# Will this change to a Trainium2 kernel pass its check?

The kernel runs 3 model parts in a row (pythia1b, helium, granmoe) on the 8 cores of one Trainium2 chip. It is written with Tile and Bass and kept as a source tree under src/, which a build step joins into one file. The check builds it, runs it in the instruction-level simulator with the race detector on, and compares the outputs with a reference. The source before the change passes.

## The change

~~~diff
--- a/src/common/exchange.py
+++ b/src/common/exchange.py
@@ -31,17 +31,6 @@
             else:
                 masks = (get_cc_xor_peer_info(arm.logical + r, r).peer_dma_mask for r in range(1, CORES))
                 self.cc.wait_inc(sem, 2 * sum(mask.bit_count() for mask in masks), acquire=[t[:]])
-    def probe(self, order):
-        base = self.slot
-        self.slot += 7
-        for arm in self.k.tc.SwitchCoreId([ENG.Pool], n=ARMS):
-            rank = arm.logical % CORES
-            if rank:
-                peer = get_cc_xor_peer_info(arm.logical, rank)
-                self.cc.remote_sem_update(self.cc.sems[base + rank - 1], pid=peer.peer_pid, routing_id=peer.peer_routing_id, dma_engine_mask=peer.peer_dma_mask)
-            else:
-                for r in order:
-                    self.cc.wait_inc(self.cc.sems[base + r - 1], get_cc_xor_peer_info(arm.logical + r, r).peer_dma_mask.bit_count(), block_collective=True)
     def at_home(self, *engines):
         for arm in self.k.tc.SwitchCoreId(engines, n=ARMS):
             if arm.logical % CORES == 0:
--- a/src/common/setup.py
+++ b/src/common/setup.py
@@ -3,11 +3,11 @@
 from src.common.vectors import FIRST, SECOND, Vectors
 def place(k):
     place = k.arena.place
-    k.ident = place("const", 0, "ident", [P, P], BF, (0, 10))
-    k.ones = place("const", 256, "ones", [P, P], BF, (0, 10))
+    k.ident = place("const", 0, "ident", [P, P], BF, (0, 11))
+    k.ones = place("const", 256, "ones", [P, P], BF, (0, 11))
     k.mask = place("const", 512, "mask", [96, 192], BF, (0, 3))
     k.swap = place("const", 896, "swap", [64, 64], BF, (0, 2))
-    k.eps = place("const", 2272, "eps", [P, 2], F32, (0, 10))
+    k.eps = place("const", 2272, "eps", [P, 2], F32, (0, 11))
     k.vectors = [Vectors(k, 1024, FIRST, "a"), Vectors(k, 2304, SECOND, "b")]
 def early(k):
     nc = k.nc
--- a/src/common/vectors.py
+++ b/src/common/vectors.py
@@ -11,7 +11,7 @@
         self.quad = names is FIRST
         shape = [self.count // 4, 4 * P] if self.quad else [self.count, P]
         self.rows = place("part" if self.quad else "const", 0 if self.quad else at, "rows_" + set_name, shape, BF, (0, 1))
-        self.cols = place("const", at + 256, "cols_" + set_name, [P, self.count], F32, (0, 10))
+        self.cols = place("const", at + 256, "cols_" + set_name, [P, self.count], F32, (0, 11))
         self.first, row = {}, 0
         for name, n in names:
             self.first[name] = row
--- a/src/granmoe/plan.py
+++ b/src/granmoe/plan.py
@@ -3,29 +3,29 @@
 class Plan:
     def __init__(self, k):
         a = k.arena.place
-        self.w_q = a("tail", 0, "g_w_q", [P, K, P], BF, (0, 9))
-        self.w_kv = a("tail", 2048, "g_w_kv", [P, K, P], BF, (0, 9))
-        self.rot = a("tail", 4096, "g_rot", [P, 3, P], BF, (0, 9))
+        self.w_q = a("tail", 0, "g_w_q", [P, K, P], BF, (0, 10))
+        self.w_kv = a("tail", 2048, "g_w_kv", [P, K, P], BF, (0, 10))
+        self.rot = a("tail", 4096, "g_rot", [P, 3, P], BF, (0, 10))
         self.sel = a("hid", 0, "g_sel", [P, 2, P], BF, (0, 2))
         self.swp = a("hid", 512, "g_swp", [P, 2, P], BF, (0, 2))
         self.angles = a("hid", 1024, "g_angles", [P, 2, 32], BF, (0, 2))
-        self.w_o = a("mlp", 36864, "g_w_o", [P, 2, 1024], BF, (7, 9))
-        self.keys = [a("hm", 3072 * j, f"g_keys{j}", [P, 24, 64], BF, (7, 8)) for j in range(3)]
-        self.v = [a("early", 40960 + 3072 * j, f"g_v{j}", [P, 24, 64], BF, (8, 9)) for j in range(3)]
-        self.kt = a("early", 0, "g_kt", [P, PAIRS, KEYS], BF, (8, 9))
-        self.y1 = a("early", 14336, "g_y1", [P, K, ROWS], BF, (9, 10))
-        self.sq = a("early", 14720, "g_sq", [P, K, ROWS], BF, (9, 9))
-        self.h = a("early", 15104, "g_h", [P, K, ROWS], BF, (9, 9))
-        self.root = a("early", 15488, "g_root", [P, ROWS], F32, (9, 9))
-        self.qkv = a("early", 15584, "g_qkv", [P, 2, ROWS], BF, (9, 9))
-        self.qb = a("early", 15680, "g_qb", [P, PAIRS * 52], BF, (9, 9))
-        self.vn = a("early", 16928, "g_vn", [ROWS, 64], BF, (9, 9))
-        self.p = a("early", 17056, "g_p", [48, KEYS], BF, (9, 9))
-        self.pt = a("early", 17728, "g_pt", [P, 3, 48], BF, (9, 9))
-        self.mix = a("early", 18016, "g_mix", [P, 2, ROWS], BF, (9, 9))
-        self.y2 = a("early", 18112, "g_y2", [P, K, ROWS], BF, (10, 10))
-        self.rows = a("early", 18496, "g_rows", [ROWS, 1024], BF, (10, 10))
-        self.soft = a("early", 20544, "g_soft", [48, 4], F32, (9, 9))
-        self.part = a("small", 11904, "g_part", [P, 192], BF, (9, 10))
-        self.recv = a("small", 3072, "g_recv", [P, 8, 192], BF, (0, 10))
+        self.w_o = a("mlp", 36864, "g_w_o", [P, 2, 1024], BF, (8, 10))
+        self.keys = [a("hm", 3072 * j, f"g_keys{j}", [P, 24, 64], BF, (8, 9)) for j in range(3)]
+        self.v = [a("early", 40960 + 3072 * j, f"g_v{j}", [P, 24, 64], BF, (9, 10)) for j in range(3)]
+        self.kt = a("early", 0, "g_kt", [P, PAIRS, KEYS], BF, (9, 10))
+        self.y1 = a("early", 14336, "g_y1", [P, K, ROWS], BF, (10, 11))
+        self.sq = a("early", 14720, "g_sq", [P, K, ROWS], BF, (10, 10))
+        self.h = a("early", 15104, "g_h", [P, K, ROWS], BF, (10, 10))
+        self.root = a("early", 15488, "g_root", [P, ROWS], F32, (10, 10))
+        self.qkv = a("early", 15584, "g_qkv", [P, 2, ROWS], BF, (10, 10))
+        self.qb = a("early", 15680, "g_qb", [P, PAIRS * 52], BF, (10, 10))
+        self.vn = a("early", 16928, "g_vn", [ROWS, 64], BF, (10, 10))
+        self.p = a("early", 17056, "g_p", [48, KEYS], BF, (10, 10))
+        self.pt = a("early", 17728, "g_pt", [P, 3, 48], BF, (10, 10))
+        self.mix = a("early", 18016, "g_mix", [P, 2, ROWS], BF, (10, 10))
+        self.y2 = a("early", 18112, "g_y2", [P, K, ROWS], BF, (11, 11))
+        self.rows = a("early", 18496, "g_rows", [ROWS, 1024], BF, (11, 11))
+        self.soft = a("early", 20544, "g_soft", [48, 4], F32, (10, 10))
+        self.part = a("small", 11904, "g_part", [P, 192], BF, (10, 11))
+        self.recv = a("small", 3072, "g_recv", [P, 8, 192], BF, (0, 11))
 
--- a/src/helium/plan.py
+++ b/src/helium/plan.py
@@ -3,20 +3,20 @@
 class Plan:
     def __init__(self, k):
         a = k.arena.place
-        self.w_gate = [a("early", at, f"w_gate{i}", [P, K, PARTS[i][1]], BF, (3, 7)) for i, at in enumerate((0, 32768))]
-        self.w_up = [a("early", at, f"h_w_up{i}", [P, K, PARTS[i][1]], BF, (3, 7)) for i, at in enumerate((16384, 44544))]
-        self.w_down = [a("mlp", 8192 * (1 + i), f"h_w_down{i}", [P, 2, 2048], BF, (7, 8)) for i in range(3)]
-        self.w_down.append(a("mlp", 32768, "h_w_down3", [P, 1, 2048], BF, (7, 8)))
-        self.g = [a("early", 56320 + 768 * i, f"g{i}", [P, ROWS], F32, (7, 7)) for i in range(2)]
-        self.u = [a("early", 57856 + 768 * i, f"u{i}", [P, ROWS], F32, (7, 7)) for i in range(2)]
-        self.root = a("early", 59392, "root", [P, ROWS], F32, (7, 7))
-        self.sq = [a("hm", 9216 + 1536 * i, f"sq{i}", [P, 4, ROWS], BF, (7, 7)) for i in range(2)]
-        self.h = [a("part", 6144 + 3072 * j, f"h{j}", [P, 8, ROWS], BF, (7, 7)) for j in range(2)]
-        self.hid = [a("hid", 384 * f, f"h_hid{f}", [P, ROWS], BF, (7, 8)) for f in range(len(FF))]
-        self.part = a("part", 6144, "h_part", [P, 16, ROWS], BF, (8, 9))
-        self.recv = a("att", 5376, "h_recv", [P, 8, 2, ROWS], BF, (5, 10))
-        self.last = a("small", 11520, "last_part", [P, 8, 24], BF, (8, 9))
-        self.last_recv = a("small", 0, "last_recv", [P, 8, 8, 24], BF, (0, 9))
-        self.own = [a("small", 7680 + 384 * j, f"h_own{j}", [P, ROWS], BF, (9, 10)) for j in range(2)]
-        self.rows = a("early", 24576, "h_rows", [96, 2, 8, 256], BF, (9, 10))
+        self.w_gate = [a("early", at, f"w_gate{i}", [P, K, PARTS[i][1]], BF, (3, 8)) for i, at in enumerate((0, 32768))]
+        self.w_up = [a("early", at, f"h_w_up{i}", [P, K, PARTS[i][1]], BF, (3, 8)) for i, at in enumerate((16384, 44544))]
+        self.w_down = [a("mlp", 8192 * (1 + i), f"h_w_down{i}", [P, 2, 2048], BF, (8, 9)) for i in range(3)]
+        self.w_down.append(a("mlp", 32768, "h_w_down3", [P, 1, 2048], BF, (8, 9)))
+        self.g = [a("early", 56320 + 768 * i, f"g{i}", [P, ROWS], F32, (8, 8)) for i in range(2)]
+        self.u = [a("early", 57856 + 768 * i, f"u{i}", [P, ROWS], F32, (8, 8)) for i in range(2)]
+        self.root = a("early", 59392, "root", [P, ROWS], F32, (8, 8))
+        self.sq = [a("hm", 9216 + 1536 * i, f"sq{i}", [P, 4, ROWS], BF, (8, 8)) for i in range(2)]
+        self.h = [a("part", 6144 + 3072 * j, f"h{j}", [P, 8, ROWS], BF, (8, 8)) for j in range(2)]
+        self.hid = [a("hid", 384 * f, f"h_hid{f}", [P, ROWS], BF, (8, 9)) for f in range(len(FF))]
+        self.part = a("part", 6144, "h_part", [P, 16, ROWS], BF, (9, 10))
+        self.recv = a("att", 5376, "h_recv", [P, 8, 2, ROWS], BF, (5, 11))
+        self.last = a("small", 11520, "last_part", [P, 8, 24], BF, (9, 10))
+        self.last_recv = a("small", 0, "last_recv", [P, 8, 8, 24], BF, (0, 10))
+        self.own = [a("small", 7680 + 384 * j, f"h_own{j}", [P, ROWS], BF, (10, 11)) for j in range(2)]
+        self.rows = a("early", 24576, "h_rows", [96, 2, 8, 256], BF, (10, 11))
 
--- a/src/pythia1b/down.py
+++ b/src/pythia1b/down.py
@@ -11,6 +11,7 @@
     engine = nc.scalar if d // 2 % 2 else nc.vector
     there = evacuate.copy(k, engine, bank, done, p.part[half][d % 2][:, d // 2, :], bank.f[:, 0:HALF])
     s.frees(there, p.part[half][d % 2])
+    k.mark["down"] = there
     return done
 def tiles(k, s, half, which):
     p = k.py
--- a/src/pythia1b/plan.py
+++ b/src/pythia1b/plan.py
@@ -10,16 +10,16 @@
         self.xt = a("early", 36864, "xt", [P, K, ROWS], BF, (1, 2))
         self.ha = a("early", 49152, "ha", [P, K, ROWS], BF, (1, 2))
         self.hm = a("hm", 0, "hm", [P, K, ROWS], BF, (1, 6))
-        self.w_o = a("mlp", 0, "w_o", [P, 2, 2048], BF, (0, 9))
+        self.w_o = a("mlp", 0, "w_o", [P, 2, 2048], BF, (0, 10))
         self.w_up = [a("mlp", 8192 * (1 + i), f"w_up{i}", [P, 4, 1024], BF, (0, 6)) for i in range(4)]
-        self.w_down = [a("mlp", 8192 * (5 + i), f"w_down{i}", [P, 2, 2048], BF, (0, 9)) for i in range(4)]
+        self.w_down = [a("mlp", 8192 * (5 + i), f"w_down{i}", [P, 2, 2048], BF, (0, 10)) for i in range(4)]
         self.stats = a("att", 5376, "stats", [P, 3, 4, 6], F32, (1, 1))
         self.mv = a("att", 5664, "mv", [P, 3, 5], F32, (1, 1))
         self.soft = a("const", 1536, "soft", [Q, 4, 4], F32, (3, 4))
-        self.bias = a("const", 1600, "bias_od", [P, 2], F32, (0, 10))
+        self.bias = a("const", 1600, "bias_od", [P, 2], F32, (0, 11))
         self.xc = a("att", 0, "xc", [P, 3, 256], BF, (1, 6))
         self.angles = [a("att", 1536 + 384 * i, f"angles{i}", [P, 3, 64], BF, (0, 1)) for i in range(2)]
-        self.xct = a("att", 2304, "xct", [P, 2, ROWS], BF, (0, 10))
+        self.xct = a("att", 2304, "xct", [P, 2, ROWS], BF, (0, 11))
         self.cos = a("att", 3840, "cos", [64, ROWS], BF, (0, 2))
         self.sin = a("att", 4608, "sin", [64, ROWS], BF, (0, 2))
         self.k = a("att", 5376, "k", [P, 2, ROWS], BF, (2, 4))
@@ -28,12 +28,12 @@
         self.turn = a("att", 9984, "turn", [64, 2, ROWS], F32, (2, 2))
         self.p = [a("att", 9984 + 768 * i, f"p{i}", [Q, ROWS], BF, (3, 4)) for i in range(4)]
         self.pt = [a("att", 3840, "pt_early", [P, 2, HALF], BF, (4, 4)), a("att", 13056, "pt_late", [P, 3, HALF], BF, (4, 4))]
-        self.mix = [a("att", 1536, "mix_early", [P, 2, HALF], BF, (4, 9)), a("att", 4608, "mix_late", [P, 2, HALF], BF, (4, 5))]
-        self.hid = [[a("hid", 3072 * (1 - h) + 384 * f, f"hid{h}{f}", [P, HALF], BF, (4, 5) if h else (6, 9)) for f in range(FF_TILES)] for h in range(2)]
-        self.part = [[a("part", 3072 * j, f"part{h}{j}", [P, 8, HALF], BF, (5, 6) if h else (9, 10)) for j in range(2)] for h in range(2)]
+        self.mix = [a("att", 1536, "mix_early", [P, 2, HALF], BF, (4, 10)), a("att", 4608, "mix_late", [P, 2, HALF], BF, (4, 5))]
+        self.hid = [[a("hid", 3072 * (1 - h) + 384 * f, f"hid{h}{f}", [P, HALF], BF, (4, 5) if h else (6, 10)) for f in range(FF_TILES)] for h in range(2)]
+        self.part = [[a("part", 3072 * j, f"part{h}{j}", [P, 8, HALF], BF, (5, 6) if h else (7, 11)) for j in range(2)] for h in range(2)]
         self.recv = [None, [a("late", 3072 * j, f"recv1{j}", [P, 8, HALF], BF, (0, 6)) for j in range(2)]]
-        self.recv[0] = [a("late", 3072 * j, f"recv0{j}", [P, 8, HALF], BF, (7, 10)) for j in range(2)]
-        self.y = [a("late", 6144 + 3072 * j, f"y{j}", [P, 8, HALF], BF, (0, 9)) for j in range(2)]
-        self.own = [[a("small", 6144 + 768 * (1 - h) + 384 * j, f"own{h}{j}", [P, HALF], BF, (5, 10)) for j in range(2)] for h in range(2)]
-        self.rows = [a("early", (32768, 50176)[h], f"rows{h}", [Q, 2, 8, 256], BF, (9, 10)) for h in range(2)]
+        self.recv[0] = [a("att", 11520, "recv00", [P, 8, HALF], BF, (5, 11)), a("late", 3072, "recv01", [P, 8, HALF], BF, (8, 11))]
+        self.y = [a("late", 6144 + 3072 * j, f"y{j}", [P, 8, HALF], BF, (0, 10)) for j in range(2)]
+        self.own = [[a("small", 6144 + 768 * (1 - h) + 384 * j, f"own{h}{j}", [P, HALF], BF, (5, 11)) for j in range(2)] for h in range(2)]
+        self.rows = [a("early", (32768, 50176)[h], f"rows{h}", [Q, 2, 8, 256], BF, (10, 11)) for h in range(2)]
 
--- a/src/schedule.py
+++ b/src/schedule.py
@@ -18,7 +18,7 @@
     k.py, k.he, k.gr = PythiaPlan(k), HeliumPlan(k), GranmoePlan(k)
     targets = [*k.py.recv[LATE], *k.py.recv[EARLY], *k.py.y, k.he.last_recv, k.he.recv, k.gr.recv, k.he.rows, *k.py.rows]
     with tc.manual_schedule():
-        k.x = Exchange(k, [t[:] for t in targets], 28)
+        k.x = Exchange(k, [t[:] for t in targets], 14)
         first_rows(k)
         attention_and_late_rows(k)
         late_exchange(k)
@@ -63,32 +63,29 @@
 def late_exchange(k):
     p = k.py
     with Section(k) as s:
-        up.tiles(k, s, EARLY, (0, 1, 2))
+        up.tiles(k, s, EARLY, range(8))
         fold.tile(k, s, LATE, 0)
     k.x.gather_tiles(p.y[0][:], p.own[LATE][0][:])
     with Section(k) as s:
         fold.tile(k, s, LATE, 1)
     k.x.gather_tiles(p.y[1][:], p.own[LATE][1][:])
     with Section(k) as s:
-        up.tiles(k, s, EARLY, (3, 4))
-        wait(k.nc.sync, k.mark["hid", EARLY, 4])
+        down.tiles(k, s, EARLY, EVEN[:3])
+        wait(k.nc.sync, k.mark["down"])
         k.stream.run(s, helium_load.gate_up(k, 1))
-        up.tiles(k, s, EARLY, (5, 6, 7))
+        k.stream.run(s, helium_load.down(k))
+        down.tiles(k, s, EARLY, EVEN[3:])
         k.nc.scalar.preload_act_table(ACT.Sqrt)
+    k.x.scatter_parts(p.recv[EARLY][0][:], p.part[EARLY][0][:])
 def helium(k):
     with Section(k) as s:
         gains = helium_norm.gains(k, s)
         gate.emit(k, s, gains, helium_norm.squares(k, s), range(4))
-        wait(k.nc.gpsimd, k.mark["g", 1])
-    k.x.probe((7, 6, 5, 4, 3, 2, 1))
     with Section(k) as s:
         gate.emit(k, s, None, None, range(4, 7))
         keys.pad(k, s)
-        k.stream.run(s, helium_load.down(k))
-        wait(k.nc.gpsimd, *k.stream.last)
         k.stream.run(s, granmoe_load.cache(k, "k"))
         k.stream.run(s, granmoe_load.projections(k))
-    k.x.probe((7, 6, 5, 4, 3, 2, 1))
     with Section(k) as s:
         k.stream.run(s, granmoe_load.cache(k, "v"))
         k.stream.run(s, granmoe_load.output(k))
@@ -100,9 +97,6 @@
     k.x.send(k.he.recv[:], k.he.part[:], rearrange="R p (S a) t -> S p R a t")
 def granmoe(k):
     p = k.py
-    with Section(k) as s:
-        down.tiles(k, s, EARLY, EVEN)
-    k.x.scatter_parts(p.recv[EARLY][0][:], p.part[EARLY][0][:])
     with Section(k) as s:
         keys.pairs(k, s, range(12))
         down.tiles(k, s, EARLY, ODD[:3])
~~~

## Review

The diff deletes probe from Exchange, lowers its count from 28 to 14 and moves scatter_parts of part[EARLY][0] ahead of the helium sections. This look opens src/common/exchange.py, the file of the first hunk: how are semaphores taken from the slot counter, and what do scatter_parts, gather_tiles and send wait for?

~~~text
$ cat -n src/common/exchange.py | sed -n '1,75p'
1	from concourse.replica_groups import get_cc_xor_peer_info
2	from src.common.names import CORES, ENG
3	ALL = [list(range(CORES))]
4	ARMS = 128
5	class Exchange:
6	    def __init__(self, k, targets, slots):
7	        self.k = k
8	        self.guard = k.tc.collective(replica_groups=ALL, shared_outs=targets, sems=slots)
9	        self.cc = self.guard.__enter__()
10	        self.slot = 0
11	    def close(self):
12	        self.guard.__exit__(None, None, None)
13	    def send(self, dst, src, **pattern):
14	        sem = self.cc.sems[self.slot]
15	        self.slot += 1
16	        inc = self.cc.remote_dma_broadcast_einops(dst, src, remote_sem=sem, **pattern)
17	        self.cc.wait_inc(sem, inc, acquire=[dst])
18	    def scatter_parts(self, dst, src):
19	        self.send(dst, src, rearrange="R p S t -> S p R t")
20	    def gather_tiles(self, dst, src):
21	        self.send(dst, src, repeat="R p t -> S p R t")
22	    def send_home(self, t):
23	        sem = self.cc.sems[self.slot]
24	        self.slot += 1
25	        for arm in self.k.tc.SwitchCoreId([ENG.Pool], n=ARMS):
26	            rank = arm.logical % CORES
27	            if rank:
28	                peer = get_cc_xor_peer_info(arm.logical, rank)
29	                for h in range(2):
30	                    self.cc.remote_dma(t[:, h, rank], t[:, h, 0], remote_sem=sem, pid=peer.peer_pid, routing_id=peer.peer_routing_id, dma_engine_mask=peer.peer_dma_mask)
31	            else:
32	                masks = (get_cc_xor_peer_info(arm.logical + r, r).peer_dma_mask for r in range(1, CORES))
33	                self.cc.wait_inc(sem, 2 * sum(mask.bit_count() for mask in masks), acquire=[t[:]])
34	    def probe(self, order):
35	        base = self.slot
36	        self.slot += 7
37	        for arm in self.k.tc.SwitchCoreId([ENG.Pool], n=ARMS):
38	            rank = arm.logical % CORES
39	            if rank:
40	                peer = get_cc_xor_peer_info(arm.logical, rank)
41	                self.cc.remote_sem_update(self.cc.sems[base + rank - 1], pid=peer.peer_pid, routing_id=peer.peer_routing_id, dma_engine_mask=peer.peer_dma_mask)
42	            else:
43	                for r in order:
44	                    self.cc.wait_inc(self.cc.sems[base + r - 1], get_cc_xor_peer_info(arm.logical + r, r).peer_dma_mask.bit_count(), block_collective=True)
45	    def at_home(self, *engines):
46	        for arm in self.k.tc.SwitchCoreId(engines, n=ARMS):
47	            if arm.logical % CORES == 0:
48	                yield
~~~

Lines 13-17 show send taking one semaphore and calling wait_inc with acquire on dst, so ordinary sends use one slot each; probe took seven slots, and two probes account for the fall from 28 to 14. This look opens src/schedule.py, a hunk of the diff: in what order do the steps, sends and waits run, and how many slots remain used?

~~~text
$ cat -n src/schedule.py | sed -n '1,80p'
1	from src.common import rows, setup
2	from src.common.exchange import Exchange
3	from src.common.kernel import Kernel
4	from src.common.names import ACT, ENG
5	from src.common.order import Section, wait
6	from src.granmoe import keys, load as granmoe_load, mix as granmoe_mix, norm as granmoe_norm, output, project as granmoe_project
7	from src.granmoe import rotation, scores as granmoe_scores
8	from src.granmoe.plan import Plan as GranmoePlan
9	from src.helium import down as helium_down, fold as helium_fold, gate, load as helium_load, norm as helium_norm
10	from src.helium.plan import Plan as HeliumPlan
11	from src.pythia1b import down, fold, load, mix, norm, project, scores, tables, up
12	from src.pythia1b.config import EARLY, LATE
13	from src.pythia1b.plan import Plan as PythiaPlan
14	EVEN, ODD = range(0, 16, 2), range(1, 16, 2)
15	def run(tc, ins, outs):
16	    k = Kernel(tc, ins, outs)
17	    setup.place(k)
18	    k.py, k.he, k.gr = PythiaPlan(k), HeliumPlan(k), GranmoePlan(k)
19	    targets = [*k.py.recv[LATE], *k.py.recv[EARLY], *k.py.y, k.he.last_recv, k.he.recv, k.gr.recv, k.he.rows, *k.py.rows]
20	    with tc.manual_schedule():
21	        k.x = Exchange(k, [t[:] for t in targets], 28)
22	        first_rows(k)
23	        attention_and_late_rows(k)
24	        late_exchange(k)
25	        helium(k)
26	        granmoe(k)
27	        ends(k)
28	        k.x.close()
29	    k.arena.close()
30	def first_rows(k):
31	    weights = load.weights(k)
32	    setup.early(k)
33	    with Section(k) as s:
34	        load.rows(k, s)
35	        k.stream.batch(s, k.small[0], k.vectors[0].loads(), k.nc.scalar)
36	        k.stream.batch(s, k.small[1], k.vectors[1].loads() + load.angles(k) + granmoe_load.angles(k), k.nc.sync)
37	        k.stream.run(s, weights)
38	        norm.emit(k, s)
39	    load.residual(k)
40	    project.emit(k)
41	    rotation.emit(k)
42	def attention_and_late_rows(k):
43	    p = k.py
44	    with Section(k) as s:
45	        k.stream.run(s, helium_load.gate_up(k, 0))
46	        scores.emit(k, s)
47	        up.tiles(k, s, LATE, (0, 1, 2))
48	        mix.turn(k, s, LATE)
49	        up.tiles(k, s, LATE, (3,))
50	        mix.values(k, s, LATE)
51	        up.tiles(k, s, LATE, (4,))
52	        mix.turn(k, s, EARLY)
53	        up.tiles(k, s, LATE, (5,))
54	        mix.values(k, s, EARLY)
55	        up.tiles(k, s, LATE, (6, 7))
56	        s.frees(k.mark["scores"], p.q, p.k)
57	    with Section(k) as s:
58	        tables.residual(k, s)
59	    for j, which in enumerate((EVEN, ODD)):
60	        with Section(k) as s:
61	            down.tiles(k, s, LATE, which)
62	        k.x.scatter_parts(p.recv[LATE][j][:], p.part[LATE][j][:])
63	def late_exchange(k):
64	    p = k.py
65	    with Section(k) as s:
66	        up.tiles(k, s, EARLY, (0, 1, 2))
67	        fold.tile(k, s, LATE, 0)
68	    k.x.gather_tiles(p.y[0][:], p.own[LATE][0][:])
69	    with Section(k) as s:
70	        fold.tile(k, s, LATE, 1)
71	    k.x.gather_tiles(p.y[1][:], p.own[LATE][1][:])
72	    with Section(k) as s:
73	        up.tiles(k, s, EARLY, (3, 4))
74	        wait(k.nc.sync, k.mark["hid", EARLY, 4])
75	        k.stream.run(s, helium_load.gate_up(k, 1))
76	        up.tiles(k, s, EARLY, (5, 6, 7))
77	        k.nc.scalar.preload_act_table(ACT.Sqrt)
78	def helium(k):
79	    with Section(k) as s:
80	        gains = helium_norm.gains(k, s)
~~~

Up to line 80 four sends run, two scatters at line 62 and two gathers at lines 68 and 71; the rest was cut off. This look reads the remaining lines of src/schedule.py: which sends follow, in which section are they issued, and do their slots add up to no more than 14?

~~~text
$ cat -n src/schedule.py | sed -n '78,150p'
78	def helium(k):
79	    with Section(k) as s:
80	        gains = helium_norm.gains(k, s)
81	        gate.emit(k, s, gains, helium_norm.squares(k, s), range(4))
82	        wait(k.nc.gpsimd, k.mark["g", 1])
83	    k.x.probe((7, 6, 5, 4, 3, 2, 1))
84	    with Section(k) as s:
85	        gate.emit(k, s, None, None, range(4, 7))
86	        keys.pad(k, s)
87	        k.stream.run(s, helium_load.down(k))
88	        wait(k.nc.gpsimd, *k.stream.last)
89	        k.stream.run(s, granmoe_load.cache(k, "k"))
90	        k.stream.run(s, granmoe_load.projections(k))
91	    k.x.probe((7, 6, 5, 4, 3, 2, 1))
92	    with Section(k) as s:
93	        k.stream.run(s, granmoe_load.cache(k, "v"))
94	        k.stream.run(s, granmoe_load.output(k))
95	        helium_down.tiles(k, s, range(8))
96	    k.x.send(k.he.last_recv[:], k.he.last[:], repeat="R p d t -> S p R d t")
97	    with Section(k) as s:
98	        helium_down.tiles(k, s, range(8, 16))
99	        output.zeros(k, s)
100	    k.x.send(k.he.recv[:], k.he.part[:], rearrange="R p (S a) t -> S p R a t")
101	def granmoe(k):
102	    p = k.py
103	    with Section(k) as s:
104	        down.tiles(k, s, EARLY, EVEN)
105	    k.x.scatter_parts(p.recv[EARLY][0][:], p.part[EARLY][0][:])
106	    with Section(k) as s:
107	        keys.pairs(k, s, range(12))
108	        down.tiles(k, s, EARLY, ODD[:3])
109	        h, squared = granmoe_norm.rows(k, s)
110	        rows.turn(k, s, p.own[LATE], p.rows[LATE])
111	        down.tiles(k, s, EARLY, ODD[3:4])
112	        root = granmoe_norm.root(k, s, squared)
113	        there = granmoe_project.emit(k, s, h, root)
114	        down.tiles(k, s, EARLY, ODD[4:5])
115	        new = granmoe_project.turn(k, s, there)
116	        down.tiles(k, s, EARLY, ODD[5:6])
117	        there = granmoe_scores.emit(k, s)
118	        down.tiles(k, s, EARLY, ODD[6:8])
119	    k.x.scatter_parts(p.recv[EARLY][1][:], p.part[EARLY][1][:])
120	    k.x.send_home(p.rows[LATE])
121	    rows.store(k, [ENG.SP], [(k.nc.sync, p.rows[LATE], k.outs[0], 192)])
122	    with Section(k) as s:
123	        there = granmoe_mix.turn(k, s, there)
124	        there = granmoe_mix.values(k, s, there, new)
125	        output.project(k, s, there)
126	    k.x.send(k.gr.recv[:], k.gr.part[:], repeat="R p n -> S p R n")
127	    with Section(k) as s:
128	        marks = [helium_fold.tile(k, s, j) for j in range(2)]
129	        rows.turn(k, s, k.he.own, k.he.rows, *marks)
130	    k.x.send_home(k.he.rows)
131	def ends(k):
132	    p = k.py
133	    with Section(k) as s:
134	        fold.tile(k, s, EARLY, 0)
135	    with Section(k) as s:
136	        there = fold.tile(k, s, EARLY, 1)
137	        rows.turn(k, s, p.own[EARLY], p.rows[EARLY], there)
138	    k.x.send_home(p.rows[EARLY])
139	    with Section(k) as s:
140	        output.finish(k, s)
141	    k.nc.scalar.dma_start(out=k.outs[2][:, :], in_=k.gr.rows[:])
142	    rows.store(k, [ENG.SP, ENG.Activation], [(k.nc.sync, k.he.rows, k.outs[1], 0), (k.nc.scalar, p.rows[EARLY], k.outs[0], 0)])
~~~

Lines 62-138 hold nine sends and three send_home calls, so 12 slots fit in 14. Open hazards: h_w_down loads over w_up bytes, part[EARLY][0] over part[LATE][0] bytes, recv00 at att 11520, and core order without probes. This look follows Section and wait, imported from src/common/order.py at line 5: what do they order, and for which engine?

~~~text
$ cat -n src/common/order.py | sed -n '1,70p'
1	class Count:
2	    def __init__(self, tc, name):
3	        self.name, self.sem = name, tc.alloc_semaphore(name)
4	        self.n = 0
5	        self.entry = 0
6	        self.seen = {}
7	    def up(self, inst, after=None, by=1):
8	        if after is not None and after[1] > after[0].entry:
9	            inst.wait_op(after[0].sem, after[1] - after[0].entry, "sem-ge")
10	        inst.then_inc(self.sem, by)
11	        self.n += by
12	        return self, self.n
13	def wait(engine, *marks):
14	    for mark in marks:
15	        if mark is None:
16	            continue
17	        count, value = mark
18	        if value > count.entry and value > count.seen.get(engine, 0):
19	            engine.wait_ge(count.sem, value - count.entry)
20	            count.seen[engine] = value
21	class Section:
22	    def __init__(self, k):
23	        self.k, self.done, self.last, self.constants = k, {}, {}, {}
24	    def __enter__(self):
25	        for count in self.k.counts:
26	            count.entry = count.n
27	            count.seen = {}
28	        self.guard = self.k.tc.tile_critical(done=self.done)
29	        self.guard.__enter__()
30	        self.banks = {}
31	        self.k.section = self
32	        return self
33	    def frees(self, mark, *tensors):
34	        count, value = mark
35	        assert value > count.entry, "a mark from before this section"
36	        for t in tensors:
37	            before = self.last.get((t.name, count.name))
38	            self.last[t.name, count.name] = (count, max(value, before[1] if before else 0), t)
39	    def __exit__(self, *exc):
40	        if exc[0] is None:
41	            for bank in self.banks.values():
42	                if bank.free is not None and bank.free[1] > bank.free[0].entry:
43	                    self.frees(bank.free, bank.tensor)
44	            for count, value, t in self.last.values():
45	                self.done.setdefault((count.sem, value - count.entry), []).append(t[:])
46	            for count in self.k.counts:
47	                if count.n > count.entry:
48	                    self.done.setdefault((count.sem, count.n - count.entry), [])
49	            if self.done:
50	                self.done[next(iter(self.done))].extend(t[:] for t in self.constants.values())
51	            self.k.section = None
52	        return self.guard.__exit__(*exc)
~~~

The wait added in late_exchange names k.nc.sync alone, while stream.run issues both loads. This look greps the names stream, arena and mark: where are the stream's queues, the arena's regions and the marks set?

~~~text
$ grep -rnE 'class (Stream|Arena)|\.mark\b|stream\.last|Arena\(|Stream\(|SIZES|\.at_home\(|"late":|"att"[:,] ?[0-9]+[,)}]' src
src/schedule.py:56:        s.frees(k.mark["scores"], p.q, p.k)
src/schedule.py:74:        wait(k.nc.sync, k.mark["hid", EARLY, 4])
src/schedule.py:82:        wait(k.nc.gpsimd, k.mark["g", 1])
src/schedule.py:88:        wait(k.nc.gpsimd, *k.stream.last)
src/common/arena.py:5:    "late": 12288,
src/common/arena.py:10:    "att": 14592,
src/common/arena.py:15:class Arena:
src/common/stream.py:3:class Stream:
src/common/rows.py:13:    for _ in k.x.at_home(*engines):
src/common/kernel.py:9:        self.arena = Arena(tc.nc)
src/common/kernel.py:12:        self.stream = Stream(self)
src/common/kernel.py:15:        self.mark = {}
src/pythia1b/mix.py:13:    done = transpose.into(k, bank, pairs, Q, k.mark["p", 2 * half], k.mark["p", 2 * half + 1])
src/pythia1b/mix.py:22:    k.mark["pt", half] = there
src/pythia1b/mix.py:28:        done = matmul.group(k, bank, bank.f[:, 0:HALF], pairs, k.mark["pt", half])
src/pythia1b/mix.py:30:    k.mark["mix", half] = there
src/pythia1b/norm.py:5:    wait(k.nc.vector, k.mark["x", i])
src/pythia1b/norm.py:6:    k.mark["stats"] = k.dve.up(k.nc.vector.bn_stats(out=k.py.stats[:, i, c, :], in_=k.py.x[i][:, 512 * c:512 * c + 512]))
src/pythia1b/norm.py:9:    m = k.dve.up(nc.vector.bn_aggr(out=p.mv[:, i, 0:2], in_=p.stats[:, i]), after=k.mark["stats"])
src/pythia1b/plan.py:16:        self.stats = a("att", 5376, "stats", [P, 3, 4, 6], F32, (1, 1))
src/pythia1b/plan.py:17:        self.mv = a("att", 5664, "mv", [P, 3, 5], F32, (1, 1))
src/pythia1b/plan.py:20:        self.xc = a("att", 0, "xc", [P, 3, 256], BF, (1, 6))
src/pythia1b/plan.py:22:        self.xct = a("att", 2304, "xct", [P, 2, ROWS], BF, (0, 10))
src/pythia1b/plan.py:23:        self.cos = a("att", 3840, "cos", [64, ROWS], BF, (0, 2))
src/pythia1b/plan.py:24:        self.sin = a("att", 4608, "sin", [64, ROWS], BF, (0, 2))
src/pythia1b/plan.py:25:        self.k = a("att", 5376, "k", [P, 2, ROWS], BF, (2, 4))
src/pythia1b/plan.py:26:        self.q = a("att", 6912, "q", [P, 2, ROWS], BF, (2, 4))
src/pythia1b/plan.py:27:        self.v = a("att", 8448, "v", [P, 3, 256], BF, (2, 4))
src/pythia1b/plan.py:28:        self.turn = a("att", 9984, "turn", [64, 2, ROWS], F32, (2, 2))
src/pythia1b/plan.py:30:        self.pt = [a("att", 3840, "pt_early", [P, 2, HALF], BF, (4, 4)), a("att", 13056, "pt_late", [P, 3, HALF], BF, (4, 4))]
src/pythia1b/plan.py:31:        self.mix = [a("att", 1536, "mix_early", [P, 2, HALF], BF, (4, 9)), a("att", 4608, "mix_late", [P, 2, HALF], BF, (4, 5))]
src/pythia1b/up.py:12:    k.mark["hid", half, f] = bank.free
src/pythia1b/scores.py:22:        k.mark["p", i], k.mark["scores"] = there, done
src/pythia1b/load.py:7:        k.mark["x", i] = k.stream.batch(s, k.small[2 + i], [(p.x[i], p.x[i][:], x[i * P:(i + 1) * P, :])], k.nc.scalar)
src/pythia1b/rotary.py:9:    wait(nc.vector, there, k.mark.get("turned"))
src/pythia1b/rotary.py:13:    k.mark["turned"] = k.dve.up(nc.vector.tensor_tensor(out=t[0:64, 0, :], in0=p.turn[:, 0, :], in1=p.turn[:, 1, :], op=ALU.add), after=bank.free)
src/pythia1b/rotary.py:14:    return k.mark["turned"]
src/granmoe/mix.py:25:    wait(nc.vector, done, k.mark["mix0"])
src/granmoe/output.py:7:    k.mark["qb0"] = k.dve.up(nc.vector.memset(p.qb[:], 0.0))
src/granmoe/output.py:8:    k.mark["mix0"] = k.dve.up(nc.vector.memset(p.mix[:], 0.0))
(48 lines in all)
~~~

In src/common/order.py wait skips a mark already seen or from before the section; a Section frees tensors only through done on exit. The grep puts att at 14592 bytes, and recv00 ends at 11520+3072=14592, so it fits. This look opens src/common/stream.py, found at line 3: which queue does each load take, and what do queues wait for?

~~~text
$ cat -n src/common/stream.py | sed -n '1,50p'
1	from src.common.order import Count, wait
2	LANES = 8
3	class Stream:
4	    def __init__(self, k):
5	        self.nc = k.nc
6	        self.lanes = [Count(k.tc, f"lane{i}") for i in range(LANES)]
7	        self.last = [None] * LANES
8	        self.turn = 0
9	    def load(self, s, tensor, dst, src, queue=None):
10	        i = self.turn % LANES
11	        self.turn += 1
12	        queue = queue or self.nc.sync
13	        wait(queue, self.last[i])
14	        self.last[i] = self.lanes[i].up(queue.dma_start(out=dst, in_=src), by=16)
15	        s.frees(self.last[i], tensor)
16	        return self.last[i]
17	    def batch(self, s, count, loads, queue):
18	        for _, dst, src in loads:
19	            mark = count.up(queue.dma_start(out=dst, in_=src), by=16)
20	        s.frees(mark, *(tensor for tensor, _, _ in loads))
21	        return mark
22	    def run(self, s, loads):
23	        for tensor, dst, src in loads:
24	            self.load(s, tensor, dst, src)
~~~

The grep result for the arena gave src/common/arena.py line 15 for the class and line 10 for att. The phase numbers in the plans matter only if this class orders or checks them. This look reads src/common/arena.py: does place order overlapping tiles, refuse a clash, or leave the order to the sections?

~~~text
$ cat -n src/common/arena.py | sed -n '1,60p'
1	from concourse import mybir
2	from src.common.names import BF, F32
3	REGIONS = {
4	    "const": 2816,
5	    "late": 12288,
6	    "small": 12288,
7	    "mlp": 73728,
8	    "early": 61440,
9	    "hm": 12288,
10	    "att": 14592,
11	    "hid": 6144,
12	    "part": 12288,
13	    "tail": 4864,
14	}
15	class Arena:
16	    def __init__(self, nc):
17	        self.nc = nc
18	        self.base, at = (nc.sbuf_base + 31) // 32 * 32, 0
19	        self.guard = nc.sbuf_tensor("arena", [128, sum(REGIONS.values())], mybir.dt.uint8)
20	        self.guard.__enter__()
21	        self.start = {}
22	        for name, size in REGIONS.items():
23	            self.start[name] = at
24	            at += size
25	        self.placed = []
26	    def close(self):
27	        self.guard.__exit__(None, None, None)
28	    def place(self, region, at, name, shape, dtype, phases):
29	        size = {BF: 2, F32: 4}[dtype]
30	        for n in shape[1:]:
31	            size *= n
32	        assert at % 32 == 0 and at + size <= REGIONS[region], (name, at, size, REGIONS[region])
33	        lo = self.start[region] + at
34	        for other, a, b, life in self.placed:
35	            if lo < b and a < lo + size:
36	                assert phases[0] > life[1] or life[0] > phases[1], f"{name} {phases} meets {other} {life}"
37	        self.placed.append((name, lo, lo + size, phases))
38	        return self.nc.alloc_sbuf_tensor_at(name, shape, dtype, offset=self.base + lo)
~~~

src/common/arena.py line 36 checks declared phases, and the new ones collide nowhere in the printed plans; src/common/stream.py lines 12-14 put each run load on nc.sync, so the mark "down" orders it. Open: part[EARLY][0] now overwrites part[LATE][0] bytes sooner. Following send line 16: where does the library record the source's release?

~~~text
$ grep -rnE 'def (remote_dma\w*|wait_inc|remote_sem_update|collective|tile_critical|_\w*broadcast\w*)|local_sem|block_collective|shared_outs' lib/concourse
(library or docs, not printed)
~~~

The last grep pointed to lib/concourse/tile_rust.pyi lines 672 and 828 and lib/concourse/open_sends.py line 2, which speak of sends with local_sem; line 16 of send passes none. This look greps docs for the source side: does a later writer of part wait for the send's reads?

~~~text
$ grep -rnE '(source|src|local_sem|send).{0,120}(overwrit|reuse|complet|releas|free)|block_collective|remote.{0,60}(queue|ring|order)|acquire=' docs
(library or docs, not printed)
~~~

The docs grep did not show the source side; it pointed to docs/trainium-docs/programming-models/02-tile.md line 171, on what Tile leaves unordered. The earlier lib grep pointed to lib/concourse/tile_rust.pyi lines 672, 695 and 828. This look reads from 664 there: what does Tile track for the source of a send inside a collective?

~~~text
$ cat -n lib/concourse/tile_rust.pyi | sed -n '664,742p'
(library or docs, not printed)
~~~

Those stub lines did not show how a send's source is tracked; line 671 covers only manual dependencies. The lib grep also pointed to lib/concourse/kernels/custom_comms/integration.py line 7088, the definition of a function named collective; src/common/exchange.py line 8 opens k.tc.collective. This look reads there: what is promised for sources, shared_outs, acquire and overlapping memory?

~~~text
$ cat -n lib/concourse/kernels/custom_comms/integration.py | sed -n '7088,7167p'
(library or docs, not printed)
~~~

Those lines described custom_comms.collective, another function than tc.collective, so neither source nor shared_outs was answered. The earlier lib grep pointed to lib/concourse/tile_rust.pyi line 828, on sends, and line 849, on tile_critical, which Section enters. This look reads around both: what completion do later writers of a send's source, and entries to a critical section, wait for?

~~~text
$ cat -n lib/concourse/tile_rust.pyi | sed -n '812,890p'
(library or docs, not printed)
~~~

The last lines (tile_rust.pyi 826-829) except sends with local_sem from what a barrier waits for, and src/common/exchange.py line 16 passes no local_sem; the rule for data dependencies of a source was not printed, nor tile_critical's entry waits. The question left for the run: does the source reuse of part[LATE][0], an open hazard, hold without a race?

## Verdict

1. The change drops two probes, moves the EARLY EVEN down tiles and their scatter before helium, loads h_w_down sooner and puts recv00 at att 11520.
2. Slots: src/schedule.py 62-138 holds nine sends and three send_home calls, 12 in total, under 14.
3. Memory: recv00 ends at 11520+3072=14592, the size of att (arena.py line 10). p, turn and pt_late end by phase 4, recv00 starts at 5, h_recv ends at 5376+6144=11520. Line 36 of arena.py finds no clash among the printed plans.
4. Remote writes to recv00: in schedule.py the LATE folds (67, 70) stand before the moved scatter, and this core sends its LATE parts after mix.values (50-62). The PE order that puts the p and pt reads before down is likely; those bodies were not read.
5. h_w_down over w_up: run loads go on nc.sync (stream.py 12-14), behind the wait on "down". That mark follows the third down tile, after the up tiles.
6. Probes: in program order send_home of rows[LATE] still follows the scatter of recv[EARLY][1] (lines 119-120), and both stand after the gate work.
7. Open and weightiest: part[EARLY][0] overwrites part[LATE][0], the source of an earlier send, without helium between. The send has no local_sem, so Tile likely tracks its completion; the rule was not printed. Likely outcome: passes.

Forecast: passes.

## The check

~~~text
tile_stack_pythia1b_helium_granmoe.py: 48 modules, 1304 lines
Relative error of output 0 in the simulator: 4.121e-03
Relative error of output 1 in the simulator: 4.894e-03
Relative error of output 2 in the simulator: 5.015e-03
1 passed
~~~

## What the pass rests on

The check passed, so the source reuse of part[LATE][0] held in that run. This look greps lib/concourse/tile.py: at which lines is the docstring of wait_inc?

~~~text
$ grep -rnE 'def (wait_inc|collective|remote_dma\w*)|acquire|shared_outs|block_collective' lib/concourse/tile.py
(library or docs, not printed)
~~~

The grep pointed to lib/concourse/tile.py lines 727-806 for wait_inc, whose marker on one of the block's own semaphores, not a kept one, executes nothing itself without block_collective. This look reads 727-806: do later sends of the same block wait for arrivals whose acquire names another tile, which decides whether recv00 could have stayed in late?

~~~text
$ cat -n lib/concourse/tile.py | sed -n '727,806p'
(library or docs, not printed)
~~~

The same grep pointed to lib/concourse/tile.py lines 607-690 for the duties of the kernel and of the block. This look reads 604-683: what must a kernel itself guarantee before a peer writes a shared_outs tile, and is the local source of a send held until the send ends?

~~~text
$ cat -n lib/concourse/tile.py | sed -n '604,683p'
(library or docs, not printed)
~~~

Lines 632-636 give a send without local_sem one of Tile's completion semaphores, but do not speak of a later writer of its source; lines 627-630 leave data readiness to acquire= and acquire_for_writing=, and a plain wait_inc on one of the block's own semaphores executes nothing itself. Peers may thus scatter before y arrives. This look reads fold, called at src/schedule.py line 67: which engine reads recv[LATE][0], and what follows that read?

~~~text
$ cat -n src/pythia1b/fold.py | sed -n '1,40p'
1	from src.common import evacuate, fold
2	from src.pythia1b.config import HALF, columns
3	def tile(k, s, half, j):
4	    p = k.py
5	    bank = k.banks.next(s)
6	    recv, out = p.recv[half][j], p.own[half][j]
7	    done = fold.parts(k, bank, bank.f[:, 0:HALF], [recv[:, r, :] for r in range(8)])
8	    there = evacuate.add_tensor(k, bank, done, out[:], bank.f[:, 0:HALF], p.xct[:, j, columns(half)], p.bias[:, j:j + 1])
9	    s.frees(done, recv)
10	    s.frees(there, out, p.bias, p.xct)
11	    return there
~~~

By the docstring of wait_inc, whatever this core reads or writes in y after the acquire comes behind the arrivals, as do some other instructions listed there. This look greps src for the uses of y and for tiles in late: which readers of y stand ahead of the scatter of part[EARLY][0]?

~~~text
$ grep -rnE '\.y\[|py\.y\b|\.y,|a\("late"|place\("late"' src
src/schedule.py:19:    targets = [*k.py.recv[LATE], *k.py.recv[EARLY], *k.py.y, k.he.last_recv, k.he.recv, k.gr.recv, k.he.rows, *k.py.rows]
src/schedule.py:68:    k.x.gather_tiles(p.y[0][:], p.own[LATE][0][:])
src/schedule.py:71:    k.x.gather_tiles(p.y[1][:], p.own[LATE][1][:])
src/pythia1b/plan.py:34:        self.recv = [None, [a("late", 3072 * j, f"recv1{j}", [P, 8, HALF], BF, (0, 6)) for j in range(2)]]
src/pythia1b/plan.py:35:        self.recv[0] = [a("att", 11520, "recv00", [P, 8, HALF], BF, (5, 11)), a("late", 3072, "recv01", [P, 8, HALF], BF, (8, 11))]
src/pythia1b/plan.py:36:        self.y = [a("late", 6144 + 3072 * j, f"y{j}", [P, 8, HALF], BF, (0, 10)) for j in range(2)]
src/granmoe/norm.py:15:        inst = nc.tensor.matmul(out.rearrange("p (r j t) -> p r j t", r=4, j=2)[:, :, j, :], lhsT=k.ident[:], rhs=k.py.y[j][:, 0:4, LAST], start=False, stop=j == 1, skip_group_check=True)
src/granmoe/norm.py:23:    s.frees(done, he.last_recv, *k.py.y)
src/helium/norm.py:9:            marks.append(k.dve.up(nc.vector.tensor_scalar_mul(p.h[j][:, r, :], k.py.y[j][:, r, :], k.col("helium_g_m", 2 * r + j))))
src/helium/norm.py:10:        s.frees(marks[-1], k.py.y[j])
src/helium/norm.py:19:        there = k.act.up(nc.scalar.activation(out=p.sq[c % 2][:], in_=k.py.y[j][:, r:r + 4, :], func=ACT.Square))
src/helium/norm.py:20:        s.frees(there, k.py.y[j])
~~~

The grep showed y read in src/helium/norm.py and src/granmoe/norm.py, both after the moved scatter, so no printed reader of y stands ahead of it; fold.py lines 6-9 free recv[LATE][0] with the mark of fold.parts, whose engine was not printed. The question: does recv00 in late at 0, over recv10, still pass?

The new home of recv00, att 11520, guards it against early peers. A peer that has received this core's LATE parts may scatter EARLY part 0, since the plain wait_inc on y executes nothing and no printed reader of y stands ahead of that scatter. In att those parts already imply that p and pt were read. With recv00 at late 0 the bytes are those of recv10, which fold.tile(LATE, 0) reads on the receiving core after its LATE sends. No order then joins that read to the peer's write, so the race detector should report RaceCondition on recv00 and recv10.

~~~diff
--- a/src/pythia1b/plan.py
+++ b/src/pythia1b/plan.py
@@ -32,7 +32,7 @@
         self.hid = [[a("hid", 3072 * (1 - h) + 384 * f, f"hid{h}{f}", [P, HALF], BF, (4, 5) if h else (6, 10)) for f in range(FF_TILES)] for h in range(2)]
         self.part = [[a("part", 3072 * j, f"part{h}{j}", [P, 8, HALF], BF, (5, 6) if h else (7, 11)) for j in range(2)] for h in range(2)]
         self.recv = [None, [a("late", 3072 * j, f"recv1{j}", [P, 8, HALF], BF, (0, 6)) for j in range(2)]]
-        self.recv[0] = [a("att", 11520, "recv00", [P, 8, HALF], BF, (5, 11)), a("late", 3072, "recv01", [P, 8, HALF], BF, (8, 11))]
+        self.recv[0] = [a("late", 0, "recv00", [P, 8, HALF], BF, (7, 11)), a("late", 3072, "recv01", [P, 8, HALF], BF, (8, 11))]
         self.y = [a("late", 6144 + 3072 * j, f"y{j}", [P, 8, HALF], BF, (0, 10)) for j in range(2)]
         self.own = [[a("small", 6144 + 768 * (1 - h) + 384 * j, f"own{h}{j}", [P, HALF], BF, (5, 11)) for j in range(2)] for h in range(2)]
         self.rows = [a("early", (32768, 50176)[h], f"rows{h}", [Q, 2, 8, 256], BF, (10, 11)) for h in range(2)]
~~~

The build should succeed, because phases (7, 11) and (0, 6) do not meet in the arena. The run then likely ends in a data race: RaceCondition between a peer's write of recv00 and the fold's read of recv10.

~~~text
tile_stack_pythia1b_helium_granmoe.py: 48 modules, 1304 lines
E   concourse.bass_interp.WorkerRaceCondition: Worker process crashed during simulation: 1 (exit code 1), 2 (exit code 1), 3 (exit code 1), 4 (exit code 1), 5 (exit code 1), 6 (exit code 1), 7 (exit code 1), 8 (exit code 1)
E   Worker 1 raised bass_rust.RaceCondition: Multi-core race on timed_kernel/recv00_165: prior op issued by core 0, current op issued by core 4 (detected on core 0)
E   WRITE(timed_kernel/recv00_165) without proper synchronization with prior op READ(timed_kernel/recv10_163) which is core 0 PE instruction #658, but this WRITE is only synchronized with core 0 PE instructions through #525.
E   Prior Instruction I-1416 :  PE Matmult out=[dt.float32@bank2_set:[[512, 128], [1, 192]]] in=[dt.bfloat16@timed_kernel/recv10_163_set+768:[[1536, 128], [1, 192]], dt.bfloat16@timed_kernel/ident_94_set:[[128, 128], [1, 128]]] start_tensor_calc=False stop_tensor_calc=False tile_size=(128, 128) tile_position=(0, 0)  layer=timed_kernel
E   Current Instruction I-1576 :  PL RemoteDMABroadcastHostgenTriggerAnt wait:S[DMAHOSTGEN1_88]>=16 out=[dt.bfloat16@timed_kernel/recv00_165_set:[[1536, 128], [1, 1536]]] in=[dt.bfloat16@timed_kernel/part00_159_set:[[1536, 128], [1, 1536]]] contiguous_bytes=384 remote_sem=122 remote_sem_name=collective_4_88 local_sem_update=SyncUpdate(sync_type='semaphore', id=143, ant_name='DMAHOSTGEN1_88', update_mode='sem-add-imm', update_value=16, update_reg=None) src_stride_d=384 src_stride_i=262144 src_stride_j=0 dst_stride_s=384 dst_stride_i=262144 dst_stride_j=0 dim_i=128 dim_j=1 dst_shared=False cce=0 cce_dtype=0 replica_group_size=8 port_peer_only=False  layer=timed_kernel
E   Prior READ AP: PhysicalAccessPattern(ap=[[1536, 128], [1, 192]], offset=768, dtype=dt.bfloat16, dynamic_ap_info=None, memref='timed_kernel/recv10_163', memsetref='timed_kernel/recv10_163_set', shape_register=None, bass_ap=None)
E   Current WRITE AP: PhysicalAccessPattern(ap=[[1536, 128], [1, 192]], offset=768, dtype=dt.bfloat16, dynamic_ap_info=None, memref='timed_kernel/recv00_165', memsetref='timed_kernel/recv00_165_set', shape_register=None, bass_ap=None)
E   Shadow view of prior READ:1008
E   Shadow view of current WRITE:1008
E   Prior Instruction Traceback:
E     File "test_sim_stack_pythia1b_helium_granmoe.py", line 1161, in test_tile_stack_pythia1b_helium_granmoe
E       _rtest()
E     File "test_sim_stack_pythia1b_helium_granmoe.py", line 867, in test_tile_stack_pythia1b_helium_granmoe
E       _ret = tile_stack_pythia1b_helium_granmoe_kernel(tc, ins, outs)
E     File "src/main.py:15, in tile_stack_pythia1b_helium_granmoe_kernel
E       schedule__run(tc, ins, outs)
E     File "src/schedule.py:24, in schedule__run
E       schedule__late_exchange(k)
E     File "src/schedule.py:67, in schedule__late_exchange
E       pythia1b_fold__tile(k, s, pythia1b_config__LATE, 0)
E     File "src/pythia1b/fold.py:7, in pythia1b_fold__tile
E       done = common_fold__parts(k, bank, bank.f[:, 0:pythia1b_config__HALF], [recv[:, r, :] for r in range(8)])
E     File "src/common/fold.py:3, in common_fold__parts
E       return common_matmul__group(k, bank, out, [(k.use(k.ident)[:], part) for part in parts_], *marks)
E     File "src/common/matmul.py:7, in common_matmul__group
E       inst = nc.tensor.matmul(out, lhsT=left, rhs=right, start=i == 0, stop=i == last)
E   Current Instruction Traceback:
E     File "test_sim_stack_pythia1b_helium_granmoe.py", line 1161, in test_tile_stack_pythia1b_helium_granmoe
E       _rtest()
E     File "test_sim_stack_pythia1b_helium_granmoe.py", line 867, in test_tile_stack_pythia1b_helium_granmoe
E       _ret = tile_stack_pythia1b_helium_granmoe_kernel(tc, ins, outs)
E     File "src/main.py:15, in tile_stack_pythia1b_helium_granmoe_kernel
E       schedule__run(tc, ins, outs)
E     File "src/schedule.py:24, in schedule__run
E       schedule__late_exchange(k)
E     File "src/schedule.py:79, in schedule__late_exchange
E       k.x.scatter_parts(p.recv[pythia1b_config__EARLY][0][:], p.part[pythia1b_config__EARLY][0][:])
E     File "src/common/exchange.py:19, in scatter_parts
E       self.send(dst, src, rearrange="R p S t -> S p R t")
E     File "src/common/exchange.py:16, in send
...
E       trigger = self.tc.nc.gpsimd.remote_dma_broadcast_einops(
E     File "concourse/bass.py", line 830, in remote_dma_broadcast_einops
E   (The other workers' errors are in this exception's `raised`, and on stderr.)
1 failed
~~~

## Why

The gathers of y carry own[LATE], which src/pythia1b/fold.py computes from recv10 and recv11. Before the change the scatter of part[EARLY][0] stood after helium's reads of y (src/helium/norm.py lines 9 and 19); the change puts it ahead of them and recv00 at att 11520, outside recv10's bytes. With recv00 back at late 0 the run raised RaceCondition: core 4's write of recv00 was not synchronized with core 0's PE matmul reading recv10 in fold.tile(LATE, 0). That run isolates the placement, not the removed probes, the "down" wait, the reuse of part[LATE][0] or recv00's order after p and pt_late. In these runs, recv00 over recv10 raced when its scatter preceded the reads of y; the old source, same bytes but scattering after them, and the changed kernel, with recv00 in att, passed.

Read before the verdict: src/common/exchange.py:1-75, src/schedule.py:1-80, src/schedule.py:78-150, src/common/order.py:1-70, src/common/stream.py:1-50, src/common/arena.py:1-60, lib/concourse/tile_rust.pyi:664-742, lib/concourse/kernels/custom_comms/integration.py:7088-7167, lib/concourse/tile_rust.pyi:812-890.
